# Will this change to a Trainium2 kernel pass its check?

The kernel runs 3 model parts in a row (ast, sdxl, stablelm) on the 8 cores of one Trainium2 chip. It is written with Tile and Bass and kept as a source tree under src/, which a build step joins into one file. The check builds it, runs it in the instruction-level simulator with the race detector on, and compares the outputs with a reference. The source before the change passes.

## The change

~~~diff
--- a/src/ast/layer.py
+++ b/src/ast/layer.py
@@ -26,6 +26,7 @@
     attention.first(env, cols)
 def publish(env):
     every = env.tile("y0.all")
-    env.exchange.gather([(every[:], env.tile("y0")[:])])
+    env.exchange.clear(every)
+    env.exchange.to_first([(every[:], env.tile("y0")[:])])
     env.nc.sync.dma_start(out=env.outs[0].rearrange("(r p) c -> p r c", r=CORES), in_=every[:])
 
--- a/src/common/exchange.py
+++ b/src/common/exchange.py
@@ -1,3 +1,5 @@
+from concourse import mybir
+from concourse.libnrt import CoreAddress, get_dma_mask_from_physical, logical_to_physical_core_id
 from src.common.shapes import CORES
 EVERYONE = [list(range(CORES))]
 class Exchange:
@@ -16,4 +18,24 @@
         self.send([[pair] for pair in pairs], "repeat", "R p f -> S p R f")
     def swap(self, waves):
         self.send(waves, "rearrange", "R p S f -> S p R f")
+    def clear(self, *targets):
+        for dst in targets:
+            self.env.nc.vector.memset(dst[:, 1:, :], 0.0)
+    def to_first(self, pairs):
+        tc, targets = self.env.tc, [dst for dst, _ in pairs]
+        for dst, src in pairs:
+            self.env.nc.vector.tensor_copy(dst[:, 0, :], src)
+        with tc.collective(replica_groups=EVERYONE, shared_outs=targets, sems=len(pairs)) as group:
+            for arm in tc.SwitchCoreId([mybir.EngineType.Pool]):
+                rank = arm.logical % CORES
+                chip = [logical_to_physical_core_id(arm.logical - rank + r, arm.node_id_4) for r in range(CORES)]
+                masks = [get_dma_mask_from_physical(core, chip[0]) for core in chip]
+                first = CoreAddress.from_physical(chip[0])
+                if not rank:
+                    group.wait_entry_barrier(synchronizes=[])
+                for arrived, (dst, src) in zip(group.sems, pairs):
+                    if rank:
+                        group.remote_dma(dst[:, rank, :], src, remote_sem=arrived, pid=first.pnc, routing_id=first.rid, dma_engine_mask=masks[rank])
+                    else:
+                        group.wait_inc(arrived, sum(mask.bit_count() for mask in masks[1:]), acquire=[dst])
 
--- a/src/sdxl/layer.py
+++ b/src/sdxl/layer.py
@@ -32,6 +32,7 @@
     env.nc.vector.tensor_copy(x[:, width:], before[:, : cfg.WIDTH - width])
 def publish(env):
     every = env.tile("y1.all")
-    env.exchange.gather([(every[:], env.tile("y1")[:, : cfg.WIDTH])])
+    env.exchange.clear(every)
+    env.exchange.to_first([(every[:], env.tile("y1")[:, : cfg.WIDTH])])
     env.nc.sync.dma_start(out=env.outs[1].rearrange("(r p) c -> p r c", r=CORES), in_=every[:])
 
--- a/src/stablelm/attention.py
+++ b/src/stablelm/attention.py
@@ -28,6 +28,7 @@
         work.run([lambda i=i: heads.scores(i) for i in range(cfg.HEADS)])
         heads.run()
 def send(env):
+    env.exchange.clear(*(env.tile(f"l.yall{b}") for b, _ in enumerate(ROWS)))
     env.exchange.gather([(env.tile(f"l.mall{j}")[:], env.tile(f"l.m{j}")[:]) for j in range(BLOCKS)])
 def out(env):
     weight, back, odd = env.tile("l.wo"), env.tile("l.back"), env.tile("l.odd")
@@ -46,7 +47,7 @@
                     y = env.tile(f"l.y{b}")
                     s.do("dve", env.nc.vector.tensor_copy, y[:size, :], out[b], needs=(made,))
 def end(env):
-    env.exchange.gather([(env.tile(f"l.yall{b}")[:size], env.tile(f"l.y{b}")[:size]) for b, (_, size) in enumerate(ROWS)])
+    env.exchange.to_first([(env.tile(f"l.yall{b}")[:size], env.tile(f"l.y{b}")[:size]) for b, (_, size) in enumerate(ROWS)])
     for b, (at, size) in enumerate(ROWS):
         every = env.tile(f"l.yall{b}")
         env.nc.sync.dma_start(out=env.outs[2][at : at + size, :].rearrange("p (r c) -> p r c", r=CORES), in_=every[:size])
--- a/src/stablelm/plan.py
+++ b/src/stablelm/plan.py
@@ -36,6 +36,6 @@
         *(Buffer(f"l.m{i}", [PART, cfg.TOKENS], BF16, "l.qkv", "l.out") for i in range(cfg.MINE // PART)),
         *(Buffer(f"l.mall{i}", [PART, CORES, cfg.TOKENS], BF16, "l.attn", "l.out") for i in range(cfg.MINE // PART)),
         *(Buffer(f"l.y{b}", [PART, cfg.MINE], BF16, "l.out", "l.end") for b, _ in enumerate(ROWS)),
-        *(Buffer(f"l.yall{b}", [PART, CORES, cfg.MINE], BF16, "l.out", "l.end") for b, _ in enumerate(ROWS)),
+        *(Buffer(f"l.yall{b}", [PART, CORES, cfg.MINE], BF16, "l.attn", "l.end") for b, _ in enumerate(ROWS)),
     ]
 
~~~

## Review

The change replaces three gathers by a send to the first core. What does src/common/exchange.py hold before the change, and how does the old gather wait and signal?

~~~text
$ cat -n src/common/exchange.py | sed -n '1,40p'
1	from src.common.shapes import CORES
2	EVERYONE = [list(range(CORES))]
3	class Exchange:
4	    def __init__(self, env):
5	        self.env = env
6	    def send(self, waves, kind, pattern):
7	        tc = self.env.tc
8	        targets = [dst for wave in waves for dst, _ in wave]
9	        with tc.collective(replica_groups=EVERYONE, shared_outs=targets, sems=len(waves)) as group:
10	            for arrived, wave in zip(group.sems, waves):
11	                count = 0
12	                for dst, src in wave:
13	                    count += group.remote_dma_broadcast_einops(dst, src, remote_sem=arrived, **{kind: pattern})
14	                group.wait_inc(arrived, count, acquire=[dst for dst, _ in wave])
15	    def gather(self, pairs):
16	        self.send([[pair] for pair in pairs], "repeat", "R p f -> S p R f")
17	    def swap(self, waves):
18	        self.send(waves, "rearrange", "R p S f -> S p R f")
~~~

The old send used one collective with one semaphore per wave, a remote broadcast, and a wait_inc with acquire on every core. Which files under lib/concourse define collective, wait_entry_barrier, wait_inc, remote_dma and SwitchCoreId?

~~~text
$ grep -rnE 'def (collective|wait_entry_barrier|wait_inc|remote_dma|remote_dma_broadcast_einops|SwitchCoreId|get_dma_mask_from_physical|logical_to_physical_core_id|from_physical)\b|class (CoreAddress|.*Collective.*)' lib/concourse
(library or docs, not printed)
~~~

The names are set in tile.py, at lines 603, 727, 1108, 1200, 2266 and 2623. What does the collective context track for the entry barrier?

~~~text
$ cat -n lib/concourse/tile.py | sed -n '603,682p'
(library or docs, not printed)
~~~

What does collective do at entry and exit, and does it check what each arm of a core switch issues?

~~~text
$ cat -n lib/concourse/tile.py | sed -n '2266,2345p'
(library or docs, not printed)
~~~

Hazards so far: memory shared by the yall tiles after their lifetime moves, and memset against remote writes. The change moves the first stage of the yall tiles from l.out to l.attn in stablelm/plan.py. Which stablelm buffers have lifetimes that meet l.attn?

~~~text
$ cat -n src/stablelm/plan.py | sed -n '1,45p'
1	from src.common import columns, gathered
2	from src.common.arena import Buffer
3	from src.common.shapes import BF16, CORES, F32, PART, SHARD, blocks
4	from src.stablelm import config as cfg
5	COLUMNS = 2 * cfg.COLS + 6
6	ROWS = blocks(cfg.TOKENS, PART)
7	MEETINGS = [(b, r, at - cfg.SENT * r) for b, (at, size) in enumerate(ROWS) for r in range(CORES) if -size < at - cfg.SENT * r < cfg.SENT]
8	EARLIEST = -min(start for _, _, start in MEETINGS)
9	WINDOW = EARLIEST + max(start for _, _, start in MEETINGS)
10	def tables():
11	    return [
12	        Buffer("l.angles", [PART, 2, len(ROWS), cfg.TURNED // 2], BF16, "l.vectors", "l.tables"),
13	        Buffer("l.turned", [cfg.TURNED // 2, 2, cfg.TOKENS], BF16, "l.tables", "l.tables"),
14	        Buffer("l.raw", [PART, 2 * PART + 2], F32, "l.vectors", "l.tables"),
15	        Buffer("l.masks", [PART, 2, PART], F32, "l.vectors", "l.tables"),
16	        Buffer("l.pick", [cfg.TURNED // 2, PART], BF16, "l.tables", "l.tables"),
17	        Buffer("l.rotate", [PART, PART], BF16, "l.tables", "l.qkv"),
18	        Buffer("l.mask", [PART, 2, PART], BF16, "l.tables", "l.qkv"),
19	        Buffer("l.odd.raw", [SHARD, WINDOW + PART], F32, "l.vectors", "l.tables"),
20	        Buffer("l.odd", [SHARD, WINDOW + PART], BF16, "l.tables", "l.out"),
21	        Buffer("l.cos", [PART, cfg.TOKENS], F32, "l.tables", "l.qkv"),
22	        Buffer("l.sin", [PART, cfg.TOKENS], F32, "l.tables", "l.qkv"),
23	    ]
24	def buffers():
25	    return [
26	        *columns.buffers("l", COLUMNS, "l.vectors", "l.tables", "l.qkv"),
27	        *tables(),
28	        Buffer("l.n", [SHARD, cfg.WIDTH], BF16, "s.sum", "l.norm"),
29	        *gathered.buffers("l", cfg.COLS, cfg.GATHER_WAVES, cfg.SENT, "s.sum", "l.qkv", "s.down"),
30	        Buffer("l.back", [SHARD, CORES, cfg.MINE], BF16, "s.sum", "l.out"),
31	        Buffer("l.wqkv", [PART, cfg.COLS, 3 * cfg.MINE], BF16, "s.up", "l.qkv"),
32	        Buffer("l.wo", [PART, cfg.COLS, cfg.MINE], BF16, "s.up", "l.out"),
33	        *(Buffer(f"l.flat{i}", [PART, cfg.TOKENS], BF16, "l.qkv", "l.qkv") for i in range(4)),
34	        *(Buffer(f"l.{n}{i}", [PART, cfg.TOKENS], F32, "l.qkv", "l.qkv") for i in range(4) for n in ("straight", "crossed")),
35	        Buffer("l.qbias", [PART, 2], F32, "l.tables", "l.qkv"),
36	        *(Buffer(f"l.m{i}", [PART, cfg.TOKENS], BF16, "l.qkv", "l.out") for i in range(cfg.MINE // PART)),
37	        *(Buffer(f"l.mall{i}", [PART, CORES, cfg.TOKENS], BF16, "l.attn", "l.out") for i in range(cfg.MINE // PART)),
38	        *(Buffer(f"l.y{b}", [PART, cfg.MINE], BF16, "l.out", "l.end") for b, _ in enumerate(ROWS)),
39	        *(Buffer(f"l.yall{b}", [PART, CORES, cfg.MINE], BF16, "l.out", "l.end") for b, _ in enumerate(ROWS)),
40	    ]
~~~

The plan's buffers carry a first and a last stage, and the yall tiles join l.mall in l.attn. How does src/common/arena.py place a Buffer?

~~~text
$ cat -n src/common/arena.py | sed -n '1,80p'
1	from src.common.shapes import F32
2	ALIGN = 64
3	class Buffer:
4	    def __init__(self, name, shape, dtype, first, last):
5	        self.name, self.shape, self.dtype = name, shape, dtype
6	        self.first, self.last = first, last
7	        size = 4 if dtype == F32 else 2
8	        for n in shape[1:]:
9	            size *= n
10	        self.bytes = -(-size // ALIGN) * ALIGN
11	        self.offset = None
12	def place(buffers, stages):
13	    number = {s: i for i, s in enumerate(stages)}
14	    spans = {b.name: (number[b.first], number[b.last]) for b in buffers}
15	    done, top = [], 0
16	    for b in sorted(buffers, key=lambda b: (spans[b.name][0] - spans[b.name][1], -b.bytes)):
17	        lo, hi = spans[b.name]
18	        busy = sorted((o.offset, o.offset + o.bytes) for o in done if spans[o.name][0] <= hi and lo <= spans[o.name][1])
19	        at = 0
20	        for start, end in busy:
21	            if at + b.bytes <= start:
22	                break
23	            at = max(at, end)
24	        b.offset = at
25	        done.append(b)
26	        top = max(top, at + b.bytes)
27	    return top
28	class Arena:
29	    def __init__(self, tc, stack, buffers, stages, limit):
30	        used = place(buffers, stages)
31	        assert used <= limit, f"SBUF plan takes {used} of {limit} bytes per partition"
32	        self.used, self.buffers, self.live = used, {b.name: b for b in buffers}, {}
33	        assert len(self.buffers) == len(buffers)
34	        self.by_tensor, self.turn = {}, dict.fromkeys(GROUPS, 0)
35	        self.pool = stack.enter_context(tc.sbuf_pool(name="arena", bufs=1))
36	        self.psum_pool = stack.enter_context(tc.psum_pool(name="banks", bufs=1))
37	    def known(self, tile):
38	        self.by_tensor[tile[:].tensor.name] = tile
39	        return tile
40	    def tile(self, name):
41	        if name not in self.live:
42	            b = self.buffers[name]
43	            self.live[name] = self.known(self.pool.tile(b.shape, b.dtype, name=name.replace(".", "_"), offset=b.offset))
44	        return self.live[name]
45	    def banks(self, first, shape, dtype=F32):
46	        return self.known(self.psum_pool.tile(shape, dtype, name=f"bank{first}", offset=first * BANK_BYTES))
47	    def psum(self, group, shape, dtype=F32):
48	        firsts = GROUPS[group]
49	        self.turn[group] += 1
50	        return self.banks(firsts[self.turn[group] % len(firsts)], shape, dtype)
51	BANK_BYTES = 2048
52	GROUPS = {"wide": (0, 2), "one": (4, 5, 6, 7)}
~~~

The arena gives disjoint offsets to lifetimes that meet, so the yall move is safe unless the plan's total or a tile's order breaks. A new hazard is that seven cores now receive nothing and may raise the barrier semaphores of the next collective early. What does _collective_alloc say about shared barrier semaphores when a core receives nothing?

~~~text
$ cat -n lib/concourse/tile.py | sed -n '2337,2416p'
(library or docs, not printed)
~~~

The lines of _collective_alloc answer it: a body whose transfers do not tie every core to every other must pass alternate_barrier_sems, or a signal can count for an earlier barrier; the changed to_first passes none. Does the rest of the allocation, where the ready signal is issued, guard this in another way?

~~~text
$ cat -n lib/concourse/tile.py | sed -n '2416,2495p'
(library or docs, not printed)
~~~

In these lines the ready signal is given collective slots and shared APs to wait for, and an issue-order token; no guard against an early signal from a core that receives nothing was seen there. Which lines of lib/concourse define the barrier steps for a group of eight cores?

~~~text
$ grep -rnE 'def collective_barrier_group_sizes|[Ss]emaphore.?[Rr]ace|class .*Race|racy|different increments|premature' lib/concourse
(library or docs, not printed)
~~~

collective_barrier_group_sizes stands in tile.py at line 126. How many barrier steps does a group of eight have?

~~~text
$ cat -n lib/concourse/tile.py | sed -n '120,160p'
(library or docs, not printed)
~~~

A group of eight has a single barrier step of eight signals on one semaphore. A gather goes through Exchange.send, with the same groups as to_first and no stream. Where in lib/concourse is alternate_barrier_sems used, and does a line there refuse or guard a collective without it?

~~~text
$ grep -rnE 'alternate_barrier|next barrier|barrier before its own|counts? for the barrier' lib/concourse
(library or docs, not printed)
~~~

That grep showed no line refusing a collective without alternate_barrier_sems, but tile.py line 2571 names a core that skips the barrier wait. Does the closing check around line 2571 accept the changed body's core switch?

~~~text
$ cat -n lib/concourse/tile.py | sed -n '2530,2600p'
(library or docs, not printed)
~~~

Does the check report a semaphore race between an early ready signal and the entry barrier of to_first?

## Verdict

1. The change replaces the gathers in the two publish functions and in end by to_first: seven cores send to the first core and receive nothing. It also clears the targets and starts l.yall in l.attn.
2. Before, every core received from every peer in a gather. tile.py lines 618 to 623 state that collectives which follow each other with equal groups, stream and alternate_barrier_sems share a token and their barrier semaphores (two sets in turn with that flag, and apart from those that an entry keeps), so that a core issues neither the ready signal nor the transfers of collective k+1 before its own receives of collective k have landed; with the gathers this tied all cores.
3. Now exchange.py opens the collective on the same groups and no stream, hence on the same barrier semaphore (tile.py from line 145: one step for eight cores). Lines 2363 to 2367 demand alternate_barrier_sems when transfers do not tie every core to every other, so that no signal counts for an earlier barrier. The change does not pass it. A sender past barrier k can signal for the next collective while another core's signal k is still on its way to a third core. Lines 2425 to 2491 wait for collective slots and shared APs; no guard on this was seen. It weighs most and likely fires as a semaphore race.
4. The closing check (2564 to 2573) is met: each arm waits.
5. arena.py line 18 keeps overlapping lifetimes apart; the ready signal releases shared APs after the clear (line 2487).
6. Still open: the exact SBUF top, and whether the zeros on seven cores are compared. Both weigh less.

Forecast: semaphore race.

## The check

~~~text
tile_stack_ast_sdxl_stablelm.py: 46 modules, 1806 lines
E   concourse.bass_interp.WorkerRaceCondition: Worker process crashed during simulation: 1 (exit code 1), 2 (exit code 1), 3 (exit code 1), 4 (exit code 1), 5 (exit code 1), 6 (exit code 1), 7 (exit code 1), 8 (exit code 1)
E   Worker 1 raised bass_rust.SemaphoreRace: Pool (I-8344) waits for semaphore $255 monotonic_255 >= 192, which can be met by core 0 (I-2541) (incremented it to 178), core 7 (I-2541) (incremented it to 180), core 1 (I-2541) (incremented it to 182), core 4 (I-2541) (incremented it to 184), core 3 (I-2541) (incremented it to 186), core 5 (I-2541) (incremented it to 188), core 2 (I-2541) (incremented it to 190), core 6 (I-2541) (incremented it to 192) and also by core 4 (I-2541) (incremented it to 184), core 3 (I-2541) (incremented it to 186), core 5 (I-2541) (incremented it to 188), core 2 (I-2541) (incremented it to 190), core 6 (I-2541) (incremented it to 192), core 4 (I-3506) (incremented it to 194), core 7 (I-3506) (incremented it to 196), core 5 (I-3506) (incremented it to 198): on hardware the wait may pass after either.
E   (The other workers' errors are in this exception's `raised`, and on stderr.)
1 failed
~~~

## Finding the cause

The result confirms the semaphore race: the barrier semaphore monotonic_255 can reach 192 with signals of I-3506 in place of the missing ones of I-2541. What do the lines of wait_inc from 756 on say about collectives with alternate_barrier_sems?

~~~text
$ cat -n lib/concourse/tile.py | sed -n '756,800p'
(library or docs, not printed)
~~~

What keys and tokens do collectives with alternate_barrier_sems take in tile.py, around lines 1850 to 1925?

~~~text
$ cat -n lib/concourse/tile.py | sed -n '1850,1929p'
(library or docs, not printed)
~~~

The earlier grep pointed to tile.py line 1998, which refuses some mixed use of alternate_barrier_sems. Does that refusal apply to collectives without a stream?

~~~text
$ cat -n lib/concourse/tile.py | sed -n '1930,2005p'
(library or docs, not printed)
~~~

The message names the entry barrier's semaphore and no other defect. Which semaphores does src/ allocate itself, which bears on whether two more barrier semaphores can be had?

~~~text
$ grep -rnE 'semaphore|alloc_sem|sems|Semaphores\(' src
src/common/section.py:7:        self.sets = [{e: env.tc.alloc_semaphore(f"section{i}_{e}") for e in ENGINES} for i in range(sets)]
src/common/section.py:14:        self.env, self.name, self.sems = env, name, env.semaphores.take()
src/common/section.py:29:                self.done.setdefault((self.sems[engine], value), []).append(self.tiles[name][:])
src/common/section.py:31:                self.done.setdefault((self.sems[engine], self.count[engine]), [])
src/common/section.py:36:                self.queues[engine].wait_ge(self.sems[token.engine], token.value)
src/common/section.py:45:        instruction.then_inc(self.sems[engine], 1)
src/common/stream.py:5:        self.ring = [env.tc.alloc_semaphore(f"stream{i}") for i in range(RING)]
src/common/stream.py:6:        self.go = env.tc.alloc_semaphore("stream_go")
src/common/env.py:9:        self.semaphores = Semaphores(self)
src/common/exchange.py:11:        with tc.collective(replica_groups=EVERYONE, shared_outs=targets, sems=len(waves)) as group:
src/common/exchange.py:12:            for arrived, wave in zip(group.sems, waves):
src/common/exchange.py:28:        with tc.collective(replica_groups=EVERYONE, shared_outs=targets, sems=len(pairs)) as group:
src/common/exchange.py:36:                for arrived, (dst, src) in zip(group.sems, pairs):
~~~

The key of collectives in turn is separate, holds two semaphores for one step and needs no stream; the refusal at line 1998 is reached with a named stream, not here. Where are _get_or_alloc_barrier_monotonic_sems and its allocation defined?

~~~text
$ grep -rnE 'def _get_or_alloc_barrier_monotonic_sems|def _monotonic_semaphore_at|def .*alloc.*monotonic|ahead of ordinary|def take_collective_slots' lib/concourse
(library or docs, not printed)
~~~

The allocation of the barrier semaphores is at bass.py line 1720, with the Rust call in bass_core_rust.pyi at line 1216. On what condition does bass.py give the monotonic semaphores?

~~~text
$ cat -n lib/concourse/bass.py | sed -n '1700,1765p'
(library or docs, not printed)
~~~

Does the stub in bass_core_rust.pyi at line 1216 demand that monotonic semaphores are taken ahead of ordinary ones?

~~~text
$ cat -n lib/concourse/bass_core_rust.pyi | sed -n '1205,1235p'
(library or docs, not printed)
~~~

The ring slots are taken in tile.py at line 2115. Does a slot pass from one collective to another with another token?

~~~text
$ cat -n lib/concourse/tile.py | sed -n '2076,2150p'
(library or docs, not printed)
~~~

The barrier semaphores are taken on first use through _alloc_monotonic_semaphore, whose stub gives no condition; the slots of the ring are shared by both kinds. Which lines of lib/concourse say from which ids monotonic semaphores come and when none is left?

~~~text
$ grep -rnE '_monotonic_sems_fit|_alloc_monotonic_semaphore|fresh_semaphores_left|monotonic semaphores? (id|must|are|come|from)|MONOTONIC_[A-Z]+ =' lib/concourse
(library or docs, not printed)
~~~

The grep pointed to tile.py line 2043, which asks whether the semaphores wanted fit. What makes a semaphore set fit there, and does it matter that the first use comes after other allocations?

~~~text
$ cat -n lib/concourse/tile.py | sed -n '2008,2074p'
(library or docs, not printed)
~~~

Ids come down from the top of the range and must never have been allocated; the lines did not show which ids this kernel has used, so a refusal for want of ids stays open. With the cause shown by the message, does giving to_first its own two barrier sets in turn clear the semaphore race?

Worker 1, the first core, waits on Pool for monotonic_255 >= 192. The eight signals of I-2541 raise it to 192, but signals of I-3506 from cores 4, 7 and 5 can stand in for those of cores 0, 7 and 1. I-2541 and I-3506 are likely the ready signals of a to_first collective and of the collective after it: both use the single barrier semaphore of the eight cores (tile.py 1890 to 1892). In the old gather each core received from every peer, which kept the next signal behind (tile.py 618 to 623). In to_first seven cores receive nothing, so a core past its own barrier signals again while another core's signal has not reached the first core. The collective line of to_first set this off: it lacks alternate_barrier_sems, which tile.py 2363 to 2367 demands there.

~~~diff
--- a/src/common/exchange.py
+++ b/src/common/exchange.py
@@ -25,7 +25,7 @@
         tc, targets = self.env.tc, [dst for dst, _ in pairs]
         for dst, src in pairs:
             self.env.nc.vector.tensor_copy(dst[:, 0, :], src)
-        with tc.collective(replica_groups=EVERYONE, shared_outs=targets, sems=len(pairs)) as group:
+        with tc.collective(replica_groups=EVERYONE, shared_outs=targets, sems=len(pairs), alternate_barrier_sems=True) as group:
             for arm in tc.SwitchCoreId([mybir.EngineType.Pool]):
                 rank = arm.logical % CORES
                 chip = [logical_to_physical_core_id(arm.logical - rank + r, arm.node_id_4) for r in range(CORES)]
~~~

The build likely accepts the kernel and the semaphore race should be gone, because the collectives of to_first then count on two semaphores of their own in turn, with gathers between them that tie all cores. The outputs likely match; a shortage of semaphore ids or a comparison of the seven other cores' outputs could still fail it.

~~~text
tile_stack_ast_sdxl_stablelm.py: 46 modules, 1806 lines
Relative error of output 0 in the simulator: 3.862e-03
Relative error of output 1 in the simulator: 4.693e-03
Relative error of output 2 in the simulator: 4.713e-03
1 passed
~~~

## Why

In src/common/exchange.py, to_first has seven cores send to the first and wait for no arrivals in its collective, whereas in Exchange.send every core waits for arrivals. So no arrival in to_first holds a sender's next barrier signal back. The first run raised SemaphoreRace: Pool on worker 1 waits for monotonic_255 >= 192, which eight signals of I-2541 meet, but so do five of them with three of I-3506, from cores 4, 7 and 5. Adding alternate_barrier_sems=True to that collective was the sole edit, and the second run passed. The message does not name which to_first call raced, nor which collectives issued I-2541 and I-3506. Carried away: here sends to one core failed without alternate_barrier_sems and held with it, while gathers to every core held without it.

Read before the verdict: src/common/exchange.py:1-40, lib/concourse/tile.py:603-682, lib/concourse/tile.py:2266-2345, src/stablelm/plan.py:1-45, src/common/arena.py:1-80, lib/concourse/tile.py:2337-2416, lib/concourse/tile.py:2416-2495, lib/concourse/tile.py:120-160, lib/concourse/tile.py:2530-2600.
